# Will this change to a Trainium2 kernel pass its check?

The kernel runs 3 model parts in a row (tinyllama, hgrn, minicpm2) on the 8 cores of one Trainium2 chip. It is written with Tile and Bass and kept as a source tree under src/, which a build step joins into one file. The check builds it, runs it in the instruction-level simulator with the race detector on, and compares the outputs with a reference. The source before the change passes.

## The change

~~~diff
--- a/src/common/boxes.py
+++ b/src/common/boxes.py
@@ -27,9 +27,11 @@
         self.row_turn[c] += 1
         return box[:]
     def outputs(self):
+        flat = self.hidden(COUNT - 1)[0:BLOCK].rearrange("p r i t -> p (r i t)")
         n = CORES * 2 * P
-        flat = [self.hid[0:BLOCK, i * n : (i + 1) * n] for i in range(self.hid.shape[1] // n)]
-        return [x.rearrange("p (r f) -> p r f", r=CORES) for x in flat]
+        spare = self.wide[COUNT - 1][1 - self.turn[COUNT - 1] % 2]
+        places = [flat[:, i : i + n] for i in range(0, flat.shape[1], n)] + [spare[0:BLOCK].rearrange("p r j t -> p (r j t)")]
+        return [x.rearrange("p (r f) -> p r f", r=CORES) for x in places]
     def spare(self, c):
         n = CORES * 2
         return self.hid[:, n * STARTS[c] : n * (STARTS[c] + WIDTHS[c])].rearrange("p (r j t) -> p r j t", r=CORES, j=2)
--- a/src/minicpm2/ffn.py
+++ b/src/minicpm2/ffn.py
@@ -16,7 +16,7 @@
     return [
         Load(w_down, strips(w_down[:, 0 : HID_TILES - 1, :], rows(src[0:full, :]), 3) + strips(w_down[SKIP:P, HID_TILES - 1, :], src[full:HID, :], 3)),
     ]
-def run(kit):
+def run(kit, meanwhile):
     nc = kit.nc
     gate, up = kit.kept.pop("m_w_gu")
     x1 = kit.kept["m_x1"]
@@ -40,6 +40,7 @@
     nc.scalar.activation(act[:], both[:, 0], ACT.Silu)
     nc.vector.tensor_mul(hid[:], act[:], both[:, 1])
     down(kit, kit.kept.pop("m_w_down"), hid)
+    meanwhile()
 def down(kit, w_down, hid):
     nc = kit.nc
     last, got = kit.take("m_last"), kit.boxes.next(0, B, KT)
--- a/src/schedule.py
+++ b/src/schedule.py
@@ -38,8 +38,7 @@
         with tc.manual_schedule(engines={PE, POOL}):
             first_loads(kit)
             first_layer(kit)
-            second_layer(kit)
-            third_layer(kit)
+            third_layer(kit, second_layer(kit))
 def first_loads(kit):
     push = kit.stream.push
     push(t_embed.loads(kit))
@@ -97,25 +96,20 @@
     t_ffn.close(kit, 1)
     h_enter.send(kit, 1)
     h_enter.send_sums(kit, 1)
-    h_oproj.run(kit, 0)
     push(m_ffn.loads(kit) + m_qkv.loads(kit) + m_oproj.loads(kit), after=project(kit, 1))
-    behind = h_ffn.gate_up(kit, 0)
-    behind.held = True
-    up = behind.steps()
-    steps.run(up[:2])
-    h_oproj.run(kit, 1)
-    behind.held = False
-    behind.send()
-    steps.run(up[2:])
-    ahead = h_ffn.gate_up(kit, 1)
-    up = ahead.steps()
+    for c in range(COUNT):
+        h_oproj.run(kit, c)
+    behind, ahead = (h_ffn.gate_up(kit, c) for c in range(COUNT))
+    steps.run(behind.steps()[:2])
     m_setup.blanks(kit)
-    steps.run(up)
-    with kit.tc.issue_after(ahead.made.ins):
+    steps.run(ahead.steps())
+    steps.run(behind.steps()[2:])
+    with kit.tc.issue_after(behind.made.ins):
         m_qkv.double(kit)
-    for c in range(COUNT):
-        steps.run(h_ffn.down(kit, c).steps())
+    rest = h_ffn.down(kit, 0).steps()
+    steps.run(h_ffn.down(kit, 1).steps())
     m_qkv.enter(kit)
+    return rest
 def project(kit, c):
     groups = h_project.steps(kit, c)
     first = groups[0]()
@@ -123,16 +117,15 @@
     steps.run(groups[1:])
     h_oproj.send(kit, c, after=kept)
     return first
-def third_layer(kit):
+def third_layer(kit, rest):
     done = Outputs(kit)
-    toks = [done.turn(c, kit.kept["h_y"][c]) for c in range(COUNT)]
     outputs.store_kept(kit, 0, kit.outs[0])
     kit.stream.push(m_cache.value_loads(kit) + m_ffn.down_loads(kit), after=m_qkv.run(kit))
     m_attention.scores(kit)
     m_attention.mix(kit)
-    mark = m_oproj.run(kit, meanwhile=lambda: outputs.store_kept(kit, 1, kit.outs[0]))
+    mark = m_oproj.run(kit, meanwhile=lambda: steps.run(rest))
     for c in range(COUNT):
-        done.store(c, toks[c], kit.outs[1], after=mark)
-    m_ffn.run(kit)
+        done.store(c, done.turn(c, kit.kept["h_y"][c]), kit.outs[1], after=mark)
+    m_ffn.run(kit, meanwhile=lambda: outputs.store_kept(kit, 1, kit.outs[0]))
     m_close.run(kit)
 
~~~

## Review

The diff moves the layer-2 down projection of chunk 0 into the third layer and relocates output staging in src/common/boxes.py. How is the box memory laid out, and how are turns taken in it?

~~~text
$ cat -n src/common/boxes.py | sed -n '1,60p'
1	from src.common.arena import Buf, each
2	from src.common.chunks import BLOCK, COUNT, STARTS, T, TOKENS, WIDTHS
3	from src.common.types import BF16, CORES, P
4	HID_TILES = 4
5	PLAN = [
6	    *[b for i in range(2) for b in each(f"box{i}", (P, CORES, 2, T), BF16, "start", "end")],
7	    *[b for i in range(2) for b in each(f"row_box{i}", (CORES, 2, T), BF16, "start", "end")],
8	    Buf("hid_box", (P, CORES * HID_TILES * TOKENS), BF16, "start", "end"),
9	]
10	class Boxes:
11	    def __init__(self, arena):
12	        self.wide = [[arena.take(f"box{i}{c}") for i in range(2)] for c in range(COUNT)]
13	        self.rows = [[arena.take(f"row_box{i}{c}") for i in range(2)] for c in range(COUNT)]
14	        self.hid = arena.take("hid_box")
15	        self.turn, self.row_turn = [0] * COUNT, [0] * COUNT
16	    def all(self):
17	        pairs = [box for kind in (self.wide, self.rows) for pair in kind for box in pair]
18	        return [box[:] for box in (*pairs, self.hid)]
19	    def next(self, c, width=None, parts=2):
20	        box = self.wide[c][self.turn[c] % 2]
21	        self.turn[c] += 1
22	        width = width or WIDTHS[c]
23	        flat = box[:].rearrange("p r j t -> p (r j t)")
24	        return flat[:, 0 : CORES * parts * width].rearrange("p (r j t) -> p r j t", r=CORES, j=parts)
25	    def next_row(self, c):
26	        box = self.rows[c][self.row_turn[c] % 2]
27	        self.row_turn[c] += 1
28	        return box[:]
29	    def outputs(self):
30	        n = CORES * 2 * P
31	        flat = [self.hid[0:BLOCK, i * n : (i + 1) * n] for i in range(self.hid.shape[1] // n)]
32	        return [x.rearrange("p (r f) -> p r f", r=CORES) for x in flat]
33	    def spare(self, c):
34	        n = CORES * 2
35	        return self.hid[:, n * STARTS[c] : n * (STARTS[c] + WIDTHS[c])].rearrange("p (r j t) -> p r j t", r=CORES, j=2)
36	    def hidden(self, c):
37	        n = CORES * HID_TILES
38	        return self.hid[:, n * STARTS[c] : n * (STARTS[c] + WIDTHS[c])].rearrange("p (r i t) -> p r i t", r=CORES, i=HID_TILES)
~~~

The box file shows hidden(c) and spare(c) are slices of hid_box and outputs() gets new places inside hidden(COUNT - 1) and one wide box. What is the order of the layers in src/schedule.py?

~~~text
$ cat -n src/schedule.py | sed -n '1,80p'
1	from src.common import boxes, consts, outputs, steps, workspace
2	from src.common.arena import Arena
3	from src.common.banks import Banks
4	from src.common.chunks import COUNT
5	from src.common.evac import Evac
6	from src.common.exchange import Line
7	from src.common.kit import Kit
8	from src.common.outputs import Outputs
9	from src.common.stream import Stream
10	from src.common.types import PE, POOL
11	from src.hgrn import enter as h_enter
12	from src.hgrn import ffn as h_ffn
13	from src.hgrn import oproj as h_oproj
14	from src.hgrn import plan as h_plan
15	from src.hgrn import project as h_project
16	from src.hgrn import vectors as h_vectors
17	from src.minicpm2 import attention as m_attention
18	from src.minicpm2 import cache as m_cache
19	from src.minicpm2 import close as m_close
20	from src.minicpm2 import ffn as m_ffn
21	from src.minicpm2 import oproj as m_oproj
22	from src.minicpm2 import plan as m_plan
23	from src.minicpm2 import qkv as m_qkv
24	from src.minicpm2 import setup as m_setup
25	from src.tinyllama import attention as t_attention
26	from src.tinyllama import embed as t_embed
27	from src.tinyllama import ffn as t_ffn
28	from src.tinyllama import oproj as t_oproj
29	from src.tinyllama import plan as t_plan
30	from src.tinyllama import qkv as t_qkv
31	from src.tinyllama import vectors as t_vectors
32	def run(tc, ins, outs):
33	    plan = [*consts.PLAN, *workspace.PLAN, *boxes.PLAN, *outputs.PLAN, *t_plan.PLAN, *h_plan.PLAN, *m_plan.PLAN]
34	    with tc.sbuf_pool(name="arena", bufs=1) as sbuf, tc.psum_pool(name="banks", bufs=1) as psum:
35	        arena = Arena(sbuf, plan)
36	        mail = boxes.Boxes(arena)
37	        kit = Kit(tc, tc.nc, ins, outs, arena, Banks(psum), Stream(tc), mail, Line(tc, mail.all()))
38	        with tc.manual_schedule(engines={PE, POOL}):
39	            first_loads(kit)
40	            first_layer(kit)
41	            second_layer(kit)
42	            third_layer(kit)
43	def first_loads(kit):
44	    push = kit.stream.push
45	    push(t_embed.loads(kit))
46	    kit.start()
47	    push(t_embed.small_loads(kit) + t_qkv.loads(kit))
48	    kit.find_core()
49	    push(t_oproj.loads(kit))
50	def vectors(kit):
51	    t_vectors.add(kit)
52	    h_vectors.add(kit)
53	    m_setup.vectors(kit)
54	    return kit.vectors.loads()
55	def first_layer(kit):
56	    push = kit.stream.push
57	    t_qkv.double_key(kit)
58	    t_embed.run(kit)
59	    t_qkv.run(kit)
60	    loads = t_ffn.loads(kit)
61	    push(vectors(kit) + m_cache.key_loads(kit) + loads[:4])
62	    t_attention.start(kit)
63	    t_attention.scores(kit, 2)
64	    t_attention.scores(kit, 1)
65	    t_attention.mix(kit, 2)
66	    t_attention.scores(kit, 0)
67	    t_attention.mix(kit, 1)
68	    t_oproj.send(kit, 1)
69	    t_attention.mix(kit, 0)
70	    t_oproj.send(kit, 0)
71	    kit.vectors.finish()
72	    h_project.biases(kit)
73	    m_setup.matrices(kit)
74	    evac = Evac(kit.nc)
75	    m_cache.turn_keys(kit, evac, range(0, 6))
76	    for c in range(COUNT):
77	        t_oproj.run(kit, c)
78	    m_cache.turn_keys(kit, evac, range(6, 12))
79	    wave = t_ffn.gate_up(kit, 0).wave_steps(4)
80	    mark = wave[0]()
~~~

Line 2 of the box file imports its sizes from src/common/chunks.py. What are the values of STARTS, BLOCK, BLOCKS and T there?

~~~text
$ cat -n src/common/chunks.py | sed -n '1,25p'
1	TOKENS = 384
2	WIDTHS = (256, 128)
3	STARTS = (0, 256)
4	COUNT = len(WIDTHS)
5	WIDEST = max(WIDTHS)
6	BLOCK = 128
7	BLOCKS = tuple(w // BLOCK for w in WIDTHS)
8	T, H = "t", "h"
9	def fill(shape, c):
10	    return tuple({T: WIDTHS[c], H: BLOCKS[c]}.get(n, n) for n in shape)
11	def overlap(lo, hi):
12	    for c, start in enumerate(STARTS):
13	        a, b = max(lo, start), min(hi, start + WIDTHS[c])
14	        if a < b:
15	            yield c, a - start, b - start, a - lo
~~~

The chunks file gives WIDTHS (256, 128) and BLOCK 128, and schedule lines 32 to 80 give the first layer's start. Next come the lines of src/hgrn/ffn.py, whose gate_up steps the change reorders.

~~~text
$ grep -rnE '.*' src/hgrn/ffn.py
1:from src.common import glu, norms
2:from src.common.stream import Load
3:from src.common.types import CORES, P
4:from src.common.weights import Weights, rows, zipped
5:from src.hgrn.config import D, HID_TILES, KT, OWN, OWNERS
6:def loads(kit):
7:    kit.kept["h_w_gu"] = pair = [Weights(kit, f"h_w_{name}", KT, 1) for name in ("gate", "up")]
8:    return zipped(*[w.loads((0, rows(kit.ins[f"hgrn_w_m{name}"]))) for w, name in zip(pair, ("gate", "up"))])
9:def down_loads(kit):
10:    tile = kit.take("h_w_down.0")
11:    kit.kept["h_w_down"] = Weights(kit, "h_w_down", CORES * len(HID_TILES), 1, [tile])
12:    return [Load(tile, ((tile[:], rows(kit.ins["hgrn_w_mdown"][:, kit.own_clipped(OWN, D)])),))]
13:def gate_up(kit, c):
14:    gx_all, ss_all = kit.kept["h_feed"][c]
15:    rstd, hid = kit.take(f"h_rstd{c}"), kit.take(f"h_hid{c}")
16:    factors = norms.Factors(kit, ss_all[0:OWNERS], f"h_rstd_col{c}", rstd, D)
17:    feed = [(k, gx_all[:, k // 2, k % 2, :]) for k in range(KT)]
18:    return glu.GateUp(kit, feed, kit.kept["h_w_gu"], HID_TILES, factors, hid, box(kit, c))
19:def box(kit, c):
20:    return kit.boxes.hidden(c)
21:def down(kit, c):
22:    y = kit.take(f"h_y{c}")
23:    kit.kept.setdefault("h_y", []).append(y)
24:    return glu.Down(kit, box(kit, c), kit.kept["h_w_down"], HID_TILES, kit.kept["h_x1"][c][:], y[:])
~~~

Next come the lines of src/common/outputs.py, which stage and store the rows of the result.

~~~text
$ grep -rnE '.*' src/common/outputs.py
1:from src.common.arena import Buf, each
2:from src.common.chunks import BLOCK, BLOCKS, H, STARTS, T
3:from src.common.types import BF16, CORES, P
4:PLAN = [
5:    *each("y_tok", (BLOCK, H, 2 * P), BF16, "h_ffn1", "m_close"),
6:    *each("y_keep", (P, CORES, 2, T), BF16, "h_project", "m_ffn"),
7:    Buf("y_all", (BLOCK, max(BLOCKS), CORES * 2 * P), BF16, "h_close", "m_close"),
8:]
9:def keep(kit, c, y_all):
10:    tile = kit.kept[f"y_keep{c}"] = kit.take(f"y_keep{c}")
11:    return kit.nc.scalar.copy(tile[:], y_all)
12:def store_kept(kit, c, out):
13:    nc, y, tok = kit.nc, kit.kept.pop(f"y_keep{c}"), kit.arena.again("y_all")
14:    for i in range(BLOCKS[c]):
15:        for lo in range(0, CORES, 4):
16:            ps = kit.bank("tr", [BLOCK, 8, P], dtype=BF16)
17:            for r in range(lo, lo + 4):
18:                for j in range(2):
19:                    nc.tensor.transpose(ps[:, 2 * (r - lo) + j, :], y[:, r, j, i * BLOCK : (i + 1) * BLOCK], kit.consts.ident[:])
20:            nc.scalar.copy(tok[:, i, lo * 2 * P : (lo + 4) * 2 * P], ps[:].rearrange("p k f -> p (k f)"))
21:        row = STARTS[c] + i * BLOCK
22:        nc.sync.dma_start(out=out[row : row + BLOCK, :], in_=tok[:, i, :])
23:class Outputs:
24:    def __init__(self, kit):
25:        self.kit, self.places = kit, kit.boxes.outputs()
26:    def turn(self, c, y):
27:        nc = self.kit.nc
28:        tok = self.kit.take(f"y_tok{c}")
29:        ps = self.kit.bank("tr", [BLOCK, BLOCKS[c], 2, P], dtype=BF16)
30:        for i in range(BLOCKS[c]):
31:            for j in range(2):
32:                nc.tensor.transpose(ps[:, i, j, :], y[:, j, i * BLOCK : (i + 1) * BLOCK], self.kit.consts.ident[:])
33:        nc.scalar.copy(tok[:], ps[:].rearrange("p i j f -> p i (j f)"))
34:        return tok
35:    def store(self, c, tok, out, after=None):
36:        owners = out.shape[-1] // (2 * P)
37:        for i in range(BLOCKS[c]):
38:            got, lo = self.places.pop(0), STARTS[c] + i * BLOCK
39:            self.kit.line.gather(got, tok[:, i, :], "R p f -> S p R f", after)
40:            done = self.kit.nc.sync.dma_start(out=out[lo : lo + BLOCK, :].rearrange("p (r f) -> p r f", r=owners), in_=got[:, 0:owners, :])
(41 lines in all)
~~~

src/hgrn/ffn.py takes h_y in the order of down calls, and Outputs pops places in store order. Two hazards to check are the arena lifetime of y_keep and the last used box of chunk 1. How does the arena place buffers?

~~~text
$ cat -n src/common/arena.py | sed -n '1,80p'
1	from dataclasses import dataclass
2	from concourse import mybir
3	from src.common.chunks import BLOCK, COUNT, H, fill
4	from src.common.epochs import INDEX
5	ALIGN = 64
6	LIMIT = 212_736
7	SMALL = 1024
8	SEED = 7
9	@dataclass(frozen=True)
10	class Buf:
11	    name: str
12	    shape: tuple
13	    dtype: object
14	    born: str
15	    dies: str
16	    @property
17	    def bytes(self):
18	        n = mybir.dt.size(self.dtype)
19	        for extent in self.shape[1:]:
20	            n *= extent
21	        return -(-n // ALIGN) * ALIGN
22	    def meets(self, other):
23	        return INDEX[self.born] <= INDEX[other.dies] and INDEX[other.born] <= INDEX[self.dies]
24	def each(name, shape, dtype, born, dies):
25	    return [Buf(f"{name}{c}", fill(shape, c), dtype, born, dies) for c in range(COUNT)]
26	def split_col(name, born, dies):
27	    out = each(name, (BLOCK, H), mybir.dt.float32, born, dies)
28	    return out + [Buf(f"{name}{c}_split", fill((BLOCK, 2, H), c), mybir.dt.bfloat16, born, dies) for c in range(COUNT)]
29	def fit(order):
30	    at, top, placed = {}, 0, []
31	    for b in order:
32	        spot = 0
33	        for lo, hi in sorted((at[p.name], at[p.name] + p.bytes) for p in placed if p.meets(b)):
34	            if spot + b.bytes <= lo:
35	                break
36	            spot = max(spot, hi)
37	        at[b.name] = spot
38	        top = max(top, spot + b.bytes)
39	        placed.append(b)
40	    return at, top
41	def pack(bufs, rounds=600):
42	    order = sorted(bufs, key=lambda b: (b.bytes < SMALL, INDEX[b.born] - INDEX[b.dies], -b.bytes))
43	    large = sum(b.bytes >= SMALL for b in bufs)
44	    at, top = fit(order)
45	    seed = SEED
46	    for _ in range(rounds):
47	        if top <= LIMIT:
48	            break
49	        seed = (seed * 1103515245 + 12345) % 2**31
50	        i, j = seed // 7 % large, seed // 7919 % large
51	        trial = list(order)
52	        trial.insert(j, trial.pop(i))
53	        found = fit(trial)
54	        if found[1] <= top:
55	            order, (at, top) = trial, found
56	    assert top <= LIMIT, f"the plan needs {top} bytes a partition"
57	    return at
58	class Arena:
59	    def __init__(self, pool, bufs):
60	        self.pool, self.bufs, self.at = pool, {b.name: b for b in bufs}, pack(bufs)
61	        assert len(self.bufs) == len(bufs), "two buffers of one name"
62	    def take(self, name):
63	        b = self.bufs.pop(name)
64	        return self.pool.tile(list(b.shape), b.dtype, name=name, offset=self.at[name])
65	    def again(self, name):
66	        b = self.bufs[name]
67	        return self.pool.tile(list(b.shape), b.dtype, name=name, offset=self.at[name])
68	    def take_chunks(self, name, count):
69	        return [self.take(f"{name}{i}") for i in range(count)]
~~~

The arena packs buffers by born and dies epochs and takes them at fixed offsets, with no change of epochs in the diff. Which lives does src/minicpm2/plan.py give to the third layer's tiles?

~~~text
$ grep -rnE '.*' src/minicpm2/plan.py
1:from src.common import weights
2:from src.common.arena import Buf
3:from src.common.types import BF16, CORES, F32, P
4:from src.minicpm2.config import B, D, E, G, HEADS, HID, HID_TILES, KT, PAIRS, PAST, POS_TILES
5:ROW = PAST + 1
6:QKV = G * 2 * E + 2 * E + E
7:PLAN = [
8:    Buf("m_v_sb", (P, B, POS_TILES * E), BF16, "h_close", "m_attend"),
9:    Buf("m_kT", (P, PAIRS, ROW), BF16, "t_mix", "m_attend"),
10:    Buf("m_w_once", (P, KT, (G + 2) * E), BF16, "h_ffn", "h_ffn1"),
11:    Buf("m_w_qkv", (P, KT, QKV), BF16, "h_ffn1", "m_qkv"),
12:    Buf("m_w_o", (E, G, D), BF16, "h_ffn", "m_mix"),
13:    *weights.bufs("m_w_gate", KT, HID, 1, "h_mix", "m_ffn"),
14:    *weights.bufs("m_w_up", KT, HID, 1, "h_mix", "m_ffn"),
15:    Buf("m_w_down", (P, HID_TILES, D), BF16, "h_close", "m_ffn"),
16:    Buf("m_rot", (P, P), BF16, "start", "m_qkv"),
17:    Buf("m_pick", (P, E), BF16, "start", "m_mix"),
18:    Buf("m_spread", (B, HEADS), BF16, "start", "m_attend"),
19:    Buf("m_qb", (P, (PAIRS + 1) * HEADS), BF16, "h_ffn1", "m_attend"),
20:    Buf("m_x_own", (P, 2, B), BF16, "h_close", "m_qkv"),
21:    Buf("m_sq", (P, KT, B), BF16, "m_qkv", "m_ffn"),
22:    Buf("m_xg", (P, KT, B), BF16, "m_qkv", "m_qkv"),
23:    Buf("m_rstd_col", (B, 1), F32, "m_qkv", "m_qkv"),
24:    Buf("m_rstd_split", (B, 2, 1), BF16, "m_qkv", "m_qkv"),
25:    Buf("m_rstd", (P, B), F32, "m_qkv", "m_qkv"),
26:    Buf("m_raw", (P, G + 1, B), BF16, "m_qkv", "m_qkv"),
27:    Buf("m_v_new", (B, 2, E), BF16, "m_qkv", "m_attend"),
28:    Buf("m_v_rep", (HEADS, P), BF16, "m_qkv", "m_attend"),
29:    Buf("m_p", (HEADS, ROW), BF16, "m_attend", "m_attend"),
30:    Buf("m_top", (HEADS, 1), F32, "m_attend", "m_attend"),
31:    Buf("m_sum", (HEADS, 1), F32, "m_attend", "m_attend"),
32:    Buf("m_pT", (P, POS_TILES + 3, HEADS), BF16, "m_attend", "m_attend"),
33:    Buf("m_diag", (HEADS, 2, HEADS), BF16, "h_ffn1", "m_attend"),
34:    Buf("m_halves", (P, HEADS), BF16, "m_attend", "m_mix"),
35:    Buf("m_mix", (E, B, G), BF16, "m_mix", "m_mix"),
36:    Buf("m_part", (P, KT, B), BF16, "m_mix", "m_ffn"),
37:    Buf("m_x1", (P, KT, B), F32, "m_mix", "m_close"),
38:    Buf("m_gx", (P, KT, B), BF16, "m_ffn", "m_ffn"),
39:    Buf("m_sq2", (P, KT, B), BF16, "m_ffn", "m_ffn"),
40:    Buf("m_rstd2", (B, 1), F32, "m_ffn", "m_ffn"),
(49 lines in all)
~~~

Line 24 of src/hgrn/ffn.py passes the box to glu.Down. How do tile, send and Down work in src/common/glu.py, and what does Down read?

~~~text
$ cat -n src/common/glu.py | sed -n '35,93p'
35	    def tile(self, i):
36	        nc, lo, t = self.kit.nc, self.tiles[i], self.hid.shape[-1]
37	        if i == 0:
38	            self.factors.sums()
39	        ps = self.kit.bank("acc", [P, 2, t])
40	        for half, w in enumerate(self.weights):
41	            done = accumulate(nc, ps[:, half, :], [(w.at(k, lo, P), x) for k, x in self.feed])
42	        if i == 0:
43	            self.factors.spread()
44	        self.halves(i, ps)()
45	        return done
46	    def send(self):
47	        while self.waiting:
48	            i = self.waiting.pop(0)
49	            self.kit.line.gather(self.box[:, :, i : i + 2, :], self.hid[:, i : i + 2, :])
50	    def halves(self, i, ps):
51	        nc, t = self.kit.nc, self.hid.shape[-1]
52	        both, act = self.kit.glu_work(t)
53	        nc.vector.tensor_mul(both[:], ps[:], self.factors.out[:].unsqueeze(1).to_broadcast([P, 2, t]))
54	        nc.scalar.activation(act[:], both[:, 0, :], ACT.Silu)
55	        def join():
56	            self.made = nc.vector.tensor_mul(self.hid[:, i, :], act[:], both[:, 1, :])
57	            if self.box is not None and i % 2:
58	                self.waiting.append(i - 1)
59	                self.held or self.send()
60	        return join
61	def parts(kit, name, hid, w_down, part):
62	    tiles = range(hid.shape[1])
63	    def group(s):
64	        cols = [(2 * s + j) * P for j in range(2)]
65	        return [(lambda bank, j=j: bank[:, j, :], [(w_down.at(i, col, P), hid[:, i, :]) for i in tiles]) for j, col in enumerate(cols)]
66	    groups = [(group(s), part[:, s]) for s in range(part.shape[1])]
67	    kit.pipeline.run(name, groups, [P, 2, hid.shape[-1]], [hid, *w_down.tiles], kit.boxes.hid)
68	def close(kit, got, x1, out):
69	    nc = kit.nc
70	    ps = kit.bank("tr", list(x1.shape))
71	    for r in range(got.shape[1]):
72	        nc.tensor.matmul(ps[:].rearrange("p j t -> p (j t)"), kit.consts.ident[:], got[:, r].rearrange("p j t -> p (j t)"), start=r == 0, stop=r == got.shape[1] - 1)
73	    return nc.vector.tensor_add(out, ps[:], x1)
74	class Down:
75	    def __init__(self, kit, box, w_down, tiles, x1, out):
76	        self.kit, self.box, self.w, self.tiles, self.x1, self.out = kit, box, w_down, tiles, x1, out
77	        self.arrived = {}
78	    def steps(self):
79	        pairs = range(0, len(self.tiles), 2)
80	        return [*[lambda i=i: self.pair(i) for i in pairs], self.leave]
81	    def pair(self, first):
82	        nc, t, last = self.kit.nc, self.out.shape[-1], len(self.tiles)
83	        if first == 0:
84	            self.ps = self.kit.bank("acc", [P, 2, t])
85	        for r in range(self.box.shape[1]):
86	            for i in range(first, min(first + 2, last)):
87	                for j in range(2):
88	                    begin, end = first == r == i == j == 0, r == self.box.shape[1] - 1 and i == last - 1
89	                    lhsT = self.w.at(r * last + i, j * P, P)
90	                    done = nc.tensor.matmul(self.ps[:, j, :], lhsT, self.box[:, r, i, :], start=begin, stop=end, skip_group_check=True)
91	                    self.arrived.setdefault(first // 2, done)
92	    def leave(self):
93	        self.kit.nc.vector.tensor_add(self.out, self.ps[:], self.x1)
~~~

The lines of src/common/glu.py show that GateUp sends through a box. How does Line in src/common/exchange.py order sends, slots and semaphores between cores?

~~~text
$ grep -rnE '.*' src/common/exchange.py
1:from src.common.stream import SYNC
2:from src.common.types import CORES
3:CHIP = [list(range(CORES))]
4:MOVES = 48
5:SPREAD = "R p j t -> S p R j t"
6:DEAL = "R p S j t -> S p R j t"
7:ROWS = "R p d t -> S (R p) d t"
8:class Line:
9:    def __init__(self, tc, boxes):
10:        self.tc = tc
11:        with tc.collective(replica_groups=CHIP, shared_outs=boxes, sems=MOVES, stream="line") as self.cc:
12:            self.cc.wait_entry_barrier(synchronizes=boxes)
13:            self.free = list(self.cc.sems)
14:    def gather(self, dst, src, pattern=SPREAD, after=None):
15:        self._move(dst, src, after, repeat=pattern)
16:    def scatter(self, dst, src, pattern=DEAL):
17:        self._move(dst, src, None, rearrange=pattern)
18:    def _move(self, dst, src, after, **form):
19:        sem = self.free.pop(0)
20:        inc = self.cc.remote_dma_broadcast_einops(dst, src, remote_sem=sem, **form)
21:        if after is not None:
22:            self.tc.add_manual_dep(self.cc.last_trigger.ins, after.ins.name, SYNC, reason="leave the DMA engines to the others")
23:        self.cc.wait_inc(sem, inc, acquire=[dst])
~~~

Line.gather takes a fresh semaphore per move, and Down reads box, h_w_down and h_x1 while leave writes h_y. The open hazard is that a peer's box is overwritten before its reads end. What does m_oproj.run do, and what is mark?

~~~text
$ grep -rnE '.*' src/minicpm2/oproj.py
1:from src.common.matmul import accumulate
2:from src.common.stream import whole
3:from src.common.types import ALU, CORES, P
4:from src.minicpm2.config import B, DEPTH, E, G, KT
5:def loads(kit):
6:    kit.kept["m_w_o"] = w = kit.take("m_w_o")
7:    return [whole(w, kit.ins["minicpm2_w_o"].rearrange("(g e) n -> e g n", e=E), 3)]
8:def run(kit, meanwhile):
9:    nc = kit.nc
10:    w, mix, part, got = kit.kept.pop("m_w_o"), kit.take("m_mix"), kit.take("m_part"), kit.boxes.next(0, B, KT)
11:    one = kit.bank("acc", [E, B * G])
12:    nc.tensor.matmul(one[:], kit.kept["m_mats"][1][:], kit.kept["m_halves"][:], start=True, stop=True)
13:    nc.vector.tensor_copy(mix[:].rearrange("e b g -> e (b g)"), one[:])
14:    ps = kit.bank("acc", [P, KT, B])
15:    for m in range(KT):
16:        accumulate(nc, ps[:, m, :], [(w[:, g, m * P : (m + 1) * P], mix[:, :, g]) for g in range(G)])
17:    nc.scalar.copy(part[:], ps[:])
18:    kit.line.gather(got, part[:])
19:    meanwhile()
20:    kit.kept["m_x1"] = x1 = kit.take("m_x1")
21:    return add_parts(kit, got, kit.kept["m_x"], x1[:])
22:def add_parts(kit, got, x, out):
23:    nc = kit.nc
24:    ps = kit.bank("acc", [P, KT, B])
25:    mark = accumulate(nc, ps[:].rearrange("p k b -> p (k b)"), [(kit.consts.ident[:], got[:, r].rearrange("p k b -> p (k b)")) for r in range(CORES)])
26:    nc.vector.scalar_tensor_tensor(out, ps[:], DEPTH, x, ALU.mult, ALU.add)
27:    return mark
~~~

m_oproj.run returns the matmul of line 25 as mark, while line 26 reads m_x afterwards. What do m_qkv.enter and m_qkv.run do with the box of chunk 1?

~~~text
$ grep -rnE '.*' src/minicpm2/qkv.py
1:from src.common import norms
2:from src.common.chunks import COUNT, WIDTHS
3:from src.common.matmul import accumulate
4:from src.common.stream import Load
5:from src.common.types import ACT, P
6:from src.common.weights import rows
7:from src.minicpm2.config import B, D, E, G, KT, OWNERS, PAIRS, PAST, SCALE
8:Q, K = G * 2 * E, 2 * E
9:def loads(kit):
10:    kit.kept["m_w_once"] = once = kit.take("m_w_once")
11:    q, k, v = (rows(kit.ins[f"minicpm2_w_{name}"]) for name in "qkv")
12:    n = G * E
13:    return [Load(once, ((once[:, :, 0:n], q), (once[:, :, n : n + E], k), (once[:, :, n + E :], v)))]
14:def double(kit):
15:    once, w = kit.kept.pop("m_w_once"), kit.take("m_w_qkv")
16:    heads = once[:, :, 0 : (G + 1) * E].rearrange("p k (g e) -> p k g e", e=E)
17:    twice = w[:, :, 0 : Q + K].rearrange("p k (g d e) -> p k g d e", g=G + 1, d=2)
18:    for d in range(2):
19:        kit.nc.vector.tensor_copy(twice[:, :, :, d, :], heads)
20:    kit.nc.vector.tensor_copy(w[:, :, Q + K :], once[:, :, (G + 1) * E :])
21:    kit.kept["m_w_qkv"] = w
22:def enter(kit):
23:    x = kit.boxes.next(COUNT - 1, B)
24:    last = kit.take("m_x_own")
25:    kit.nc.vector.tensor_copy(last[:], kit.kept["h_y"][COUNT - 1][:, :, WIDTHS[-1] - B :])
26:    kit.line.gather(x, last[:])
27:    kit.kept["m_x"] = x[:, 0:OWNERS].rearrange("p r j t -> p (r j) t")
28:def run(kit):
29:    nc = kit.nc
30:    x, w = kit.kept["m_x"], kit.kept.pop("m_w_qkv")
31:    rot = kit.kept["m_mats"][0]
32:    sq, xg, rstd, col = (kit.take(f"m_{name}") for name in ("sq", "xg", "rstd", "rstd_col"))
33:    nc.vector.tensor_mul(xg[:], x, kit.vectors.cols_of("m_g_a", KT).unsqueeze(2).to_broadcast([P, KT, B]))
34:    nc.scalar.activation(sq[:], x, ACT.Square)
35:    sums = kit.bank("tr", [B, 1])
36:    first = accumulate(nc, sums[:], [(sq[:, k, :], kit.consts.ones_col[:]) for k in range(KT)])
37:    norms.finish(kit, col[:], sums[:], 1.0 / D)
38:    halves = kit.take("m_rstd_split")
39:    norms.split(kit, col[:], halves)
40:    ps = kit.bank("acc", [P, G + 1, B])
(67 lines in all)
~~~

m_x is the last box of chunk 1, which the new spare expression selects. Still open are the lives of m_last and y_keep1. What are the remaining m_ lives?

~~~text
$ cat -n src/minicpm2/plan.py | sed -n '38,52p'
38	    Buf("m_gx", (P, KT, B), BF16, "m_ffn", "m_ffn"),
39	    Buf("m_sq2", (P, KT, B), BF16, "m_ffn", "m_ffn"),
40	    Buf("m_rstd2", (B, 1), F32, "m_ffn", "m_ffn"),
41	    Buf("m_rstd2_split", (B, 2, 1), BF16, "m_ffn", "m_ffn"),
42	    Buf("m_rstd_t", (P, B), F32, "m_ffn", "m_ffn"),
43	    Buf("m_both", (P, 2, HID_TILES, B), F32, "m_ffn", "m_ffn"),
44	    Buf("m_act", (P, HID_TILES, B), F32, "m_ffn", "m_ffn"),
45	    Buf("m_hid", (P, HID_TILES, B), BF16, "m_ffn", "m_ffn"),
46	    Buf("m_last", (P, KT, B), BF16, "m_ffn", "m_close"),
47	    Buf("m_y", (P, KT, B), BF16, "m_close", "end"),
48	    Buf("m_y_tok", (B, D), BF16, "m_close", "end"),
49	]
~~~

Line opens one collective with one entry barrier. The question for the check is whether the detector reports a peer's third store against the vector read of m_x.

## Verdict

1. src/common/boxes.py: the old places lay in hid_box. The new third place is wide[1][1 - turn % 2].
2. Outputs is built after m_qkv.enter (qkv.py line 23) took wide[1][turn % 2] and raised turn. The spare is therefore the box of m_x, at the same first columns.
3. m_x is read in qkv.py line 33 by the vector engine and line 34 by the scalar engine, and again in oproj.py line 26 by the vector engine.
4. done.store waits on mark, the matmul of oproj.py line 25, ahead of that read. A sender's mark proves that each peer's part was sent, not that the peer has run line 26. exchange.py lines 11 to 22 show one entry barrier and no release by the receiver, so a peer's third gather is likely unordered with the local read. This weighs most and likely comes out as a race.
5. hidden(1), the other two places: its Down matmuls precede enter in trace order, and peers' parts follow through qkv and oproj. This is likely closed.
6. y_keep1 and m_last both live in m_ffn (plan.py line 46, outputs.py line 6), so they share no bytes. This is closed.

Forecast: data race.

## The check

~~~text
tile_stack_tinyllama_hgrn_minicpm2.py: 47 modules, 1573 lines
E   concourse.bass_interp.WorkerRaceCondition: Worker process crashed during simulation: 1 (exit code 1), 2 (exit code 1), 3 (exit code 1), 4 (exit code 1), 5 (exit code 1), 6 (exit code 1), 7 (exit code 1), 8 (exit code 1)
E   Worker 1 raised bass_rust.RaceCondition: Multi-core race on box01_102: prior op issued by core 0, current op issued by core 1 (detected on core 0)
E   WRITE(box01_102) without proper synchronization with prior op READ(box01_102) which is core 0 DVE instruction #239, but this WRITE is only synchronized with core 0 DVE instructions through #237.
E   Prior Instruction I-2962 : DVE TensorScalarPtr wait:S[PE_88]>=1630 out=[dt.float32@m_x1_2952_set:[[288, 128], [1, 288]]] in=[dt.float32@acc142_2953_set:[[288, 128], [1, 288]], 0.194, dt.bfloat16@box01_102_set:[[2048, 128], [1, 288]]] op0=AluOpType.mult reverse0=False op1=AluOpType.add reverse1=False apply_transpose=False is_tensor_scalar_addr=False is_scalar_tensor_tensor=True is_tensor_tensor_scan=False negate_second_output=False  update:S[DVE_88]++1 layer=timed_kernel
E   Current Instruction I-2981 :  PL RemoteDMABroadcastHostgenTriggerAnt wait:S[Activation_88]>=95 out=[dt.bfloat16@box01_102_set:[[2048, 128], [1, 2048]]] in=[dt.bfloat16@y_tok1_2976_set:[[256, 128], [1, 256]]] contiguous_bytes=512 remote_sem=151 remote_sem_name=collective_26_88 local_sem_update=SyncUpdate(sync_type='semaphore', id=184, ant_name='DMAHOSTGEN3_88', update_mode='sem-add-imm', update_value=16, update_reg=None) src_stride_d=0 src_stride_i=262144 src_stride_j=0 dst_stride_s=512 dst_stride_i=262144 dst_stride_j=0 dim_i=128 dim_j=1 dst_shared=False cce=0 cce_dtype=0 replica_group_size=8 port_peer_only=False  layer=timed_kernel
E   Prior READ AP: PhysicalAccessPattern(ap=[[2048, 128], [1, 288]], offset=0, dtype=dt.bfloat16, dynamic_ap_info=None, memref='box01_102', memsetref='box01_102_set', shape_register=None, bass_ap=None)
E   Current WRITE AP: PhysicalAccessPattern(ap=[[2048, 128], [1, 256]], offset=256, dtype=dt.bfloat16, dynamic_ap_info=None, memref='box01_102', memsetref='box01_102_set', shape_register=None, bass_ap=None)
E   Shadow view of prior READ:1796
E   Shadow view of current WRITE:565
E   Prior Instruction Traceback:
E     File "test_sim_stack_tinyllama_hgrn_minicpm2.py", line 1161, in test_tile_stack_tinyllama_hgrn_minicpm2
E       _rtest()
E     File "test_sim_stack_tinyllama_hgrn_minicpm2.py", line 867, in test_tile_stack_tinyllama_hgrn_minicpm2
E       _ret = tile_stack_tinyllama_hgrn_minicpm2_kernel(tc, ins, outs)
E     File "src/main.py:8, in tile_stack_tinyllama_hgrn_minicpm2_kernel
E       schedule__run(tc, ins, outs)
E     File "src/schedule.py:41, in schedule__run
E       schedule__third_layer(kit, schedule__second_layer(kit))
E     File "src/schedule.py:126, in schedule__third_layer
E       mark = minicpm2_oproj__run(kit, meanwhile=lambda: common_steps__run(rest))
E     File "src/minicpm2/oproj.py:21, in minicpm2_oproj__run
E       return minicpm2_oproj__add_parts(kit, got, kit.kept["m_x"], x1[:])
E     File "src/minicpm2/oproj.py:26, in minicpm2_oproj__add_parts
E       nc.vector.scalar_tensor_tensor(out, ps[:], minicpm2_config__DEPTH, x, common_types__ALU.mult, common_types__ALU.add)
E   Current Instruction Traceback:
E     File "test_sim_stack_tinyllama_hgrn_minicpm2.py", line 1161, in test_tile_stack_tinyllama_hgrn_minicpm2
E       _rtest()
E     File "test_sim_stack_tinyllama_hgrn_minicpm2.py", line 867, in test_tile_stack_tinyllama_hgrn_minicpm2
E       _ret = tile_stack_tinyllama_hgrn_minicpm2_kernel(tc, ins, outs)
E     File "src/main.py:8, in tile_stack_tinyllama_hgrn_minicpm2_kernel
E       schedule__run(tc, ins, outs)
E     File "src/schedule.py:41, in schedule__run
E       schedule__third_layer(kit, schedule__second_layer(kit))
E     File "src/schedule.py:128, in schedule__third_layer
E       done.store(c, done.turn(c, kit.kept["h_y"][c]), kit.outs[1], after=mark)
E     File "src/common/outputs.py:39, in store
E       self.kit.line.gather(got, tok[:, i, :], "R p f -> S p R f", after)
E     File "src/common/exchange.py:15, in gather
E       self._move(dst, src, after, repeat=pattern)
E     File "src/common/exchange.py:20, in _move
...
E       trigger = self.tc.nc.gpsimd.remote_dma_broadcast_einops(
E     File "concourse/bass.py", line 830, in remote_dma_broadcast_einops
E   (The other workers' errors are in this exception's `raised`, and on stderr.)
1 failed
~~~

## Finding the cause

The forecast held: a peer's trigger I-2981 writes box01 while the DVE read I-2962 of m_x in src/minicpm2/oproj.py line 26 is unordered. The box takes in src/hgrn should tell what lies in chunk 1's other box.

~~~text
$ grep -rnE 'boxes\.|h_feed|h_in"' src/hgrn
src/hgrn/project.py:16:    gy_all, ss_all = kit.kept["h_in"][c]
src/hgrn/enter.py:12:    y_all = kit.boxes.next(c)
src/hgrn/enter.py:18:    ss_all = kit.boxes.next_row(c)
src/hgrn/enter.py:20:    kit.kept.setdefault("h_in", []).append((y_all, ss_all))
src/hgrn/ffn.py:14:    gx_all, ss_all = kit.kept["h_feed"][c]
src/hgrn/ffn.py:20:    return kit.boxes.hidden(c)
src/hgrn/oproj.py:13:    got = kit.boxes.next(c)[0:CT]
src/hgrn/oproj.py:28:    gx_all, ss_all = kit.boxes.next(c), kit.boxes.next_row(c)
src/hgrn/oproj.py:33:    kit.kept.setdefault("h_feed", []).append((gx_all, ss_all))
~~~

The grep showed that in src/hgrn chunk 1 takes its wide boxes in enter.py line 12, oproj.py line 13 and oproj.py line 28; m_qkv.enter follows. The other box thus holds gx_all of chunk 1. The question is whether its reads are ordered before the peers' stores.

The message names core 0's DVE read of box01 at src/minicpm2/oproj.py line 26 (m_x) and core 1's third store into that box from src/common/outputs.py line 39. Boxes.next in m_qkv.enter uses wide[1][turn % 2] and raises turn, so the change's 1 - turn % 2 in outputs() of src/common/boxes.py selects that same box. The store waits on mark, the last matmul of oproj.py line 25 on the sender. That matmul needs the parts of all cores, which each core sends before its own line 26. A sender can therefore write while another core still has to read m_x. The other box, index turn % 2, holds gx_all of chunk 1, whose matmuls stand on PE ahead of the part that each core sends.

~~~diff
--- a/src/common/boxes.py
+++ b/src/common/boxes.py
@@ -29,7 +29,7 @@
     def outputs(self):
         flat = self.hidden(COUNT - 1)[0:BLOCK].rearrange("p r i t -> p (r i t)")
         n = CORES * 2 * P
-        spare = self.wide[COUNT - 1][1 - self.turn[COUNT - 1] % 2]
+        spare = self.wide[COUNT - 1][self.turn[COUNT - 1] % 2]
         places = [flat[:, i : i + n] for i in range(0, flat.shape[1], n)] + [spare[0:BLOCK].rearrange("p r j t -> p (r j t)")]
         return [x.rearrange("p (r f) -> p r f", r=CORES) for x in places]
     def spare(self, c):
~~~

The race on box01 should go away, because m_x keeps its box to itself until its last read. The third store lands in the box of chunk 1's gx_all, read before any core sends its m_oproj part. The check likely passes, with the arena's shared bytes as the remaining doubt.

~~~text
tile_stack_tinyllama_hgrn_minicpm2.py: 47 modules, 1573 lines
Relative error of output 0 in the simulator: 4.787e-03
Relative error of output 1 in the simulator: 6.377e-03
Relative error of output 2 in the simulator: 6.126e-03
1 passed
~~~

## Why

In src/common/boxes.py the change put the third output place in wide[1][1 - turn % 2]. Outputs is built after m_qkv.enter has taken a box and raised turn, so this was the box of m_x. The store is ordered after mark, the sender's last matmul in src/minicpm2/oproj.py line 25. That matmul needs every core's part, but each core sends its part in line 18, before it reads m_x in line 26. The run reported a RaceCondition on box01: core 1's remote write against core 0's DVE read in line 26. Changing only the index to turn % 2, the box of chunk 1's gx_all, made the check pass.

In these runs, stores after mark held where the last reads of a place's earlier contents were traced before the core's m_oproj part was sent, and failed where one came after.

Read before the verdict: src/common/boxes.py:1-60, src/schedule.py:1-80, src/common/chunks.py:1-25, src/common/arena.py:1-80, src/common/glu.py:35-93, src/minicpm2/plan.py:38-52.
